# Will this change to a Trainium2 kernel pass its check?

The kernel runs 3 model parts in a row (gpt2xl, stablelm, starcoder3) on the 8 cores of one Trainium2 chip. It is written with Tile and Bass and kept as a source tree under src/, which a build step joins into one file. The check builds it, runs it in the instruction-level simulator with the race detector on, and compares the outputs with a reference. The source before the change passes.

## The change

~~~diff
--- a/src/beside.py
+++ b/src/beside.py
@@ -19,6 +19,7 @@
     k.stream.issue(p.cache.value_load())
     yield from s("keys", p.cache.turn_and_load(range(6)))
     yield Until("down2")
-    k.stream.issue(*p.w3.o_loads(), after=p.finish2.sum.wait)
+    first, p.w_o3_last = p.w3.o_loads()
+    k.stream.issue(first, after=p.finish2.sum.wait)
     yield Mark("keys")
 
--- a/src/common/exchange.py
+++ b/src/common/exchange.py
@@ -25,11 +25,19 @@
         self.block = self.k.tc.collective(replica_groups=GROUPS, shared_outs=outs, sems=len(self.groups), stream=self.stream)
         self.cc = self.block.__enter__()
         self.totals, self.left = [0] * len(self.groups), [list(g) for g in self.groups]
+        self.triggers = [[] for _ in self.groups]
         return self
     def push(self, group, count):
         for move in self.left[group][:count]:
+            traced = self.k.nc.cur_bb.bb.instructions
+            before = len(traced)
             self.totals[group] += move.issue(self.cc, self.cc.sems[group])
+            self.triggers[group] += [one.name for one in traced[before:] if "RemoteDMABroadcast" in type(one).__name__]
         self.left[group] = self.left[group][count:]
+    def read_on_arrival(self, group, reader):
+        assert self.triggers[group]
+        for name in self.triggers[group]:
+            self.k.tc.declare_no_dep(reader.ins, name, reason="the arrivals cover this core's part")
     def send(self, group=0):
         self.push(group, len(self.left[group]))
         return self.cc.wait_inc(self.cc.sems[group], self.totals[group], acquire=[m.out for m in self.groups[group]])
--- a/src/filler.py
+++ b/src/filler.py
@@ -21,7 +21,7 @@
         yield from s("qkv1", qkv.project_qk(k, SECOND, att.qk, h, heads, (part,)))
     yield from order
     yield Mark("queries")
-    k.stream.issue(*p.w.up_loads(), *p.small.later_loads(), after=p.projection[0].sum.wait)
+    k.stream.issue(*p.w.up_loads(), *p.small.later_loads(), *p.w.down_loads(), after=p.projection[0].sum.wait)
     yield from s("max1", maxima.scores(SECOND.tiles, range(OWN_HEADS)))
     yield 0, 1200
     yield from s("max1", maxima.turn())
@@ -29,7 +29,7 @@
     yield Until("middle")
     p.w2 = load2.Weights(k)
     *first, two, dup, mixed = p.w2.in_loads()
-    k.stream.issue(*p.w.down_loads(), *first, after=p.norm2[0].wait)
+    k.stream.issue(*first)
     projection = p.projection[1]
     yield from s("mix1", attend.Mix(k, SECOND, heads, projection.place).run(lead=3))
     yield from s("proj1", projection.project(p.wo))
--- a/src/starcoder3/norm.py
+++ b/src/starcoder3/norm.py
@@ -37,9 +37,9 @@
             scale_shift(k, self.own[:, 16 + 4 * g : 20 + 4 * g, :], view[:, g : 16 : 4, :], *cols, temp[:, 0:BLOCKS, :])
     def moves(self):
         return [gather(self.every[:].rearrange("p r k n -> p r (k n)"), self.own[:].rearrange("p k n -> p (k n)"), "R p f -> S p R f")]
-    def pick(self):
+    def pick(self, exchange, group):
         self.k.nc.vector.memset(self.h[:, :, :, SEQS:PAD], 0.0)
         for r in range(2):
             source = self.every[:, r].rearrange("p k (s b) -> p k s b", b=SEQS)
-            self.k.nc.vector.tensor_copy(self.h[:, :, 4 * r : 4 * r + 4, 0:SEQS], source)
+            exchange.read_on_arrival(group, self.k.nc.vector.tensor_copy(self.h[:, :, 4 * r : 4 * r + 4, 0:SEQS], source))
 
--- a/src/starcoder3/out.py
+++ b/src/starcoder3/out.py
@@ -27,11 +27,12 @@
         out = self.k.outs[2][:, :].rearrange("s (r g c) -> s r g c", r=CORES, g=4)
         for g in range(4):
             queues[g % len(queues)].dma_start(out[:, :, g, :], self.out[g * SLOT : g * SLOT + B])
-def project(k, every, w, small, x, y):
+def project(k, share, exchange, group, w, small, x, y):
     nc = k.nc
     mix = k.arena.tile("mix3_t", [PARTS, HEADS, SLOT], BF16)
     nc.vector.memset(mix[:, :, B:SLOT], 0.0)
-    nc.vector.tensor_copy(mix[:, :, 0:B].rearrange("p h (r b) -> p r h b", r=CORES), every[:])
+    copy = nc.vector.tensor_copy(mix[:, :, 0:B].rearrange("p h (r b) -> p r h b", r=CORES), share.every[:])
+    exchange.read_on_arrival(group, copy)
     terms = [(mix[:, h, :], w.out_rows(h)) for h in range(HEADS)] + [(small.ones[:], small.row(IN, QC))]
     ps = k.column_tiles.run(terms, OUT_COL, [mix, *w.w_out, small.ones, small.bias])
     nc.vector.tensor_tensor(y[:], ps[:, 0:OUT_COL], x[:], ALU.add)
--- a/src/tail.py
+++ b/src/tail.py
@@ -26,12 +26,13 @@
     yield Urgent(2)
     yield from s("norm3", p.finish2.add())
     yield from s("norm3", p.norm3.run(p.finish2.y, small))
-    exchange.send(1)
+    wait = exchange.send(1)
     exchange.send(2)
     yield Until("keys")
+    k.stream.issue(p.w_o3_last, after=wait)
     p.residual3.load(p.finish2.every)
     yield 0, EXCHANGE
-    p.norm3.pick()
+    p.norm3.pick(exchange, 1)
     yield from s("qkv3", tail.projection.run(p.w3, p.norm3.h, small.rows3))
     wait = exchange.send(tail.queries)
     p.finish2.write(k.nc.sync, wait)
@@ -45,7 +46,7 @@
     exchange.send(tail.mix)
     yield from pause(0.3 * EXCHANGE)
     with k.nc.named_scope("out3"):
-        out3.project(k, tail.share.every, p.w3, small.rows3, p.residual3.x, tail.store.y)
+        out3.project(k, tail.share, exchange, tail.mix, p.w3, small.rows3, p.residual3.x, tail.store.y)
     exchange.send(tail.out)
     tail.store.write(k.nc.sync, k.nc.scalar)
     yield Until("rows")
~~~

## Review

The diff moves calls of k.stream.issue, splits p.w3.o_loads, and adds read_on_arrival with declare_no_dep in src/common/exchange.py. Which lines of src define and use issue, o_loads, down_loads, pick, send and declare_no_dep?

~~~text
$ grep -rnE 'stream\.|class Stream|def issue|o_loads|down_loads|\.pick\(|exchange\.send|\.push\(|declare_no_dep|Until\(|Mark\(' src
src/starcoder3/cache.py:16:        self.k.stream.issue(Load([raw], [(raw[:], self._source("k_past", pair))]), after=after)
src/starcoder3/load.py:23:    def o_loads(self):
src/chain.py:25:    yield Until("keys24")
src/chain.py:28:    yield Mark("projected")
src/chain.py:43:    yield Mark("middle")
src/chain.py:46:    yield Until("parts1")
src/chain.py:54:    middle.exchange.send(middle.rows)
src/chain.py:55:    yield Until("rows1")
src/chain.py:62:    k.stream.issue(*p.w3.in_loads())
src/chain.py:65:    yield Until("up1")
src/chain.py:68:    yield Mark("tail")
src/chain.py:70:    yield Mark("gate2")
src/beside.py:11:    yield Mark("keys24")
src/beside.py:13:    yield Until("projected")
src/beside.py:17:    yield Mark("own1")
src/beside.py:18:    yield Until("gate2")
src/beside.py:19:    k.stream.issue(p.cache.value_load())
src/beside.py:21:    yield Until("down2")
src/beside.py:22:    k.stream.issue(*p.w3.o_loads(), after=p.finish2.sum.wait)
src/beside.py:23:    yield Mark("keys")
src/filler.py:9:    yield Until("queries")
src/filler.py:12:    yield Mark("values")
src/filler.py:17:    yield Until("projected")
src/filler.py:23:    yield Mark("queries")
src/filler.py:24:    k.stream.issue(*p.w.up_loads(), *p.small.later_loads(), after=p.projection[0].sum.wait)
src/filler.py:28:    yield Until("values")
src/filler.py:29:    yield Until("middle")
src/filler.py:32:    k.stream.issue(*p.w.down_loads(), *first, after=p.norm2[0].wait)
src/filler.py:36:    k.stream.issue(two, dup, mixed, after=projection.sum.wait)
src/filler.py:39:    yield Mark("parts1")
src/filler.py:42:    yield Until("own1")
src/filler.py:46:    k.stream.issue(*p.w2.down_loads(), after=p.norm2[1].wait)
src/filler.py:47:    yield Mark("rows1")
src/filler.py:53:    yield Mark("up1")
src/filler.py:54:    yield Until("tail")
src/filler.py:58:    yield Until("scores3")
src/filler.py:62:    tail.exchange.send(tail.rows)
src/filler.py:63:    yield Mark("rows")
src/tail.py:24:    yield Mark("down2")
src/tail.py:29:    exchange.send(1)
(65 lines in all)
~~~

The grep showed src/tail.py:29 as exchange.send(1), Mark down2 at src/tail.py:24, and o_loads at src/starcoder3/load.py:23. It showed 40 of 65 lines, so not the class Stream. What does src/tail.py build as exchange, and what runs between the sends and the picks?

~~~text
$ cat -n src/tail.py | sed -n '1,60p'
1	from src.common.exchange import EXCHANGE, SUM, Exchange
2	from src.common.weave import Mark, Until, Urgent, pause
3	from src.gpt2xl.config import CHUNKS
4	from src.gpt2xl.finish import Finish
5	from src.starcoder3 import out as out3
6	from src.starcoder3 import qkv as qkv3
7	from src.starcoder3.attend import Attend
8	class Tail:
9	    def __init__(self, p):
10	        k = p.k
11	        self.projection = qkv3.Projection(k)
12	        self.new = qkv3.NewRows(k, self.projection.own)
13	        self.attend = Attend(k, p.pad, p.cache, self.new)
14	        self.share, self.store = out3.Share(k, self.attend.own), out3.Store(k)
15	        finish = p.last_finish = Finish(k, CHUNKS[1], p.own[1])
16	        self.exchange = add = Exchange(k, p.finish2.sum.moves(p.mlp2.part), p.norm3.moves(), p.finish2.store())
17	        self.queries, self.mix, self.out = (add.add(m) for m in (self.new.moves, self.share.moves, self.store.moves))
18	        p.finish2.sum.join(add, 0)
19	        finish.sum.join(add, add.add(finish.sum.moves(p.mlp[1].part)))
20	        self.rows = add.add(finish.store(0) + finish.store(1))
21	def run(p):
22	    k, s, small, tail = p.k, p.scoped, p.small, p.tail
23	    exchange = tail.exchange
24	    yield Mark("down2")
25	    yield from pause(SUM)
26	    yield Urgent(2)
27	    yield from s("norm3", p.finish2.add())
28	    yield from s("norm3", p.norm3.run(p.finish2.y, small))
29	    exchange.send(1)
30	    exchange.send(2)
31	    yield Until("keys")
32	    p.residual3.load(p.finish2.every)
33	    yield 0, EXCHANGE
34	    p.norm3.pick()
35	    yield from s("qkv3", tail.projection.run(p.w3, p.norm3.h, small.rows3))
36	    wait = exchange.send(tail.queries)
37	    p.finish2.write(k.nc.sync, wait)
38	    yield from pause(0.5 * EXCHANGE)
39	    with k.nc.named_scope("turn3"):
40	        qkv3.turn(k, tail.new, small.rows3, p.pad, p.cache.keys)
41	    steps = s("att3", tail.attend.run())
42	    yield next(steps)
43	    yield Mark("scores3")
44	    yield from steps
45	    exchange.send(tail.mix)
46	    yield from pause(0.3 * EXCHANGE)
47	    with k.nc.named_scope("out3"):
48	        out3.project(k, tail.share.every, p.w3, small.rows3, p.residual3.x, tail.store.y)
49	    exchange.send(tail.out)
50	    tail.store.write(k.nc.sync, k.nc.scalar)
51	    yield Until("rows")
52	    exchange.close()
~~~

The earlier grep pointed to o_loads at src/starcoder3/load.py:23, which the change splits into two names. How many loads does it return, into which tiles, and where are those tiles placed?

~~~text
$ cat -n src/starcoder3/load.py | sed -n '1,40p'
1	from src.common.stream import Load
2	from src.common.types import BF16, PARTS
3	from src.starcoder3.config import HD, HEADS, IN, KC, KT, QC, SLOT
4	class Weights:
5	    def __init__(self, k):
6	        self.k, tile = k, k.arena.tile
7	        self.w_in = [tile(f"w_in3_{i}", [PARTS, KT // 2, IN], BF16) for i in range(2)]
8	        self.w_out = [tile(f"w_o3_{i}", [PARTS, HEADS // 2, QC], BF16) for i in range(2)]
9	    def in_rows(self, kt):
10	        return self.w_in[kt // 12][:, kt % 12, :]
11	    def out_rows(self, h):
12	        return self.w_out[h // 12][:, h % 12, :]
13	    def _half(self, name, i):
14	        w = self.k.ins["starcoder3_" + name]
15	        rows = w.shape[0] // 2
16	        return w[i * rows : (i + 1) * rows, :].rearrange("(k p) c -> p k c", p=PARTS)
17	    def in_loads(self):
18	        out = []
19	        for i, t in enumerate(self.w_in):
20	            pairs = [(t[:, :, a : a + width], self._half(name, i)) for name, a, width in (("w_q", 0, QC), ("w_k", QC, KC), ("w_v", QC + KC, KC))]
21	            out.append(Load([t], pairs))
22	        return out
23	    def o_loads(self):
24	        return [Load([t], [(t[:], self._half("w_o", i))]) for i, t in enumerate(self.w_out)]
25	class Small:
26	    def __init__(self, k):
27	        tile = k.arena.tile
28	        self.k = k
29	        self.bias = tile("bias_rows", [1, 2 * QC + 2 * KC], BF16)
30	        self.ones = tile("ones_row", [1, SLOT], BF16)
31	        k.nc.gpsimd.memset(self.ones[:], 1.0)
32	        self.cs = tile("cos_sin", [PARTS, 2], BF16)
33	    def load(self):
34	        ins, at, pairs = self.k.ins, 0, []
35	        for name, width in (("b_q", QC), ("b_k", KC), ("b_v", KC), ("b_o", QC)):
36	            pairs.append((self.bias[:, at : at + width], ins["starcoder3_" + name][:].unsqueeze(0)))
37	            at += width
38	        for i, name in enumerate(("cos", "sin")):
39	            src = ins["starcoder3_" + name][0, :].unsqueeze(1)
40	            pairs += [(self.cs[a : a + HD // 2, i : i + 1], src) for a in (0, HD // 2)]
~~~

The grep gave no definition of the exchange, but the diff patches src/common/exchange.py near line 25. How are the totals, the semaphores, the acquire list and the groups set, and what does a move issue?

~~~text
$ cat -n src/common/exchange.py | sed -n '1,60p'
1	from src.common.types import CORES
2	GROUPS = [list(range(CORES))]
3	EXCHANGE = 10000
4	SUM = 9000
5	class Move:
6	    def __init__(self, form, out, src, pattern, **sizes):
7	        self.form, self.out, self.src, self.pattern = form, out, src, pattern
8	        self.sizes = dict(sizes)
9	        if form != "repeat":
10	            self.sizes["S"] = CORES
11	    def issue(self, cc, sem):
12	        return cc.remote_dma_broadcast_einops(self.out, self.src, remote_sem=sem, sizes=self.sizes or None, **{self.form: self.pattern})
13	def gather(out, src, pattern, **sizes):
14	    return Move("repeat", out, src, pattern, **sizes)
15	def scatter(out, src, pattern, **sizes):
16	    return Move("rearrange", out, src, pattern, **sizes)
17	class Exchange:
18	    def __init__(self, k, *groups, stream=None):
19	        self.k, self.stream, self.groups = k, stream, [list(g) for g in groups]
20	    def add(self, moves):
21	        self.groups.append(list(moves))
22	        return len(self.groups) - 1
23	    def open(self):
24	        outs = [m.out for g in self.groups for m in g]
25	        self.block = self.k.tc.collective(replica_groups=GROUPS, shared_outs=outs, sems=len(self.groups), stream=self.stream)
26	        self.cc = self.block.__enter__()
27	        self.totals, self.left = [0] * len(self.groups), [list(g) for g in self.groups]
28	        return self
29	    def push(self, group, count):
30	        for move in self.left[group][:count]:
31	            self.totals[group] += move.issue(self.cc, self.cc.sems[group])
32	        self.left[group] = self.left[group][count:]
33	    def send(self, group=0):
34	        self.push(group, len(self.left[group]))
35	        return self.cc.wait_inc(self.cc.sems[group], self.totals[group], acquire=[m.out for m in self.groups[group]])
36	    def close(self):
37	        assert not any(self.left)
38	        self.block.__exit__(None, None, None)
~~~

src/starcoder3/load.py:1 imports Load from src/common/stream.py, and o_loads at line 24 returns two Loads for w_o3_0 and w_o3_1, so the split fits. src/common/exchange.py:35 waits on a group's own semaphore. On which queues does issue put a Load, and what does after order?

~~~text
$ cat -n src/common/stream.py | sed -n '1,50p'
1	from src.common.order import hold
2	class Load:
3	    def __init__(self, tiles, pairs):
4	        self.tiles, self.pairs = tiles, pairs
5	class Stream:
6	    RING = 12
7	    def __init__(self, k):
8	        self.k = k
9	        self.ring = [k.tc.alloc_semaphore(f"stream{i}") for i in range(self.RING)]
10	        self.count = 0
11	    def issue(self, *loads, queue=None, after=None):
12	        for load in loads:
13	            sem = self.ring[self.count % self.RING]
14	            self.count += 1
15	            done = {(sem, 16 * len(load.pairs)): [t[:] for t in load.tiles]}
16	            with self.k.tc.tile_critical(name=f"stream{self.count}", done=done) as section:
17	                for dst, src in load.pairs:
18	                    (queue or self.k.nc.sync).dma_start(dst, src).then_inc(sem, 16)
19	            if after is not None:
20	                hold(self.k, section, after, "bulk loads keep off an exchange")
21	                after = None
~~~

The diff moves w_o3_1 and the down loads in time, and src/starcoder3/load.py:8 places w_o3 by k.arena.tile. Which lines of src place those names, or other names of weights, in the arena?

~~~text
$ grep -rnE 'w_o3|w_down|w_in3|mix3_t|w_out|w_up|def down_loads|def tile\(|class Arena' src
src/starcoder3/plan.py:12:        *[Item(f"w_in3_{i}", KT // 2 * IN, BF16, "up1", "qkv3") for i in range(2)],
src/starcoder3/plan.py:13:        *[Item(f"w_o3_{i}", HEADS // 2 * QC, BF16, "norm3", "out3") for i in range(2)],
src/starcoder3/plan.py:36:        Item("mix3_t", HEADS * SLOT, BF16, "out3", "out3"),
src/starcoder3/load.py:7:        self.w_in = [tile(f"w_in3_{i}", [PARTS, KT // 2, IN], BF16) for i in range(2)]
src/starcoder3/load.py:8:        self.w_out = [tile(f"w_o3_{i}", [PARTS, HEADS // 2, QC], BF16) for i in range(2)]
src/starcoder3/load.py:12:        return self.w_out[h // 12][:, h % 12, :]
src/starcoder3/load.py:24:        return [Load([t], [(t[:], self._half("w_o", i))]) for i, t in enumerate(self.w_out)]
src/starcoder3/out.py:32:    mix = k.arena.tile("mix3_t", [PARTS, HEADS, SLOT], BF16)
src/starcoder3/out.py:36:    ps = k.column_tiles.run(terms, OUT_COL, [mix, *w.w_out, small.ones, small.bias])
src/common/arena.py:36:class Arena:
src/common/arena.py:43:    def tile(self, name, shape, dtype):
src/gpt2xl/config.py:18:    "gpt2xl_w_up": (None, ALL),
src/gpt2xl/config.py:20:    "gpt2xl_w_down": (ALL, None),
src/gpt2xl/plan.py:36:        Item("w_up_tail", UP, BF16, "qkv0", "up1"),
src/gpt2xl/plan.py:37:        Item("w_down_last", D, BF16, "qkv0", "down1b"),
src/gpt2xl/plan.py:52:    out += [Item(f"w_up{b}", 4 * UP, BF16, "qkv0", "up1") for b in range(3)]
src/gpt2xl/plan.py:53:    out += [Item(f"w_down{i}", 2 * D, BF16, "qkv0", "down1b") for i in range(3)]
src/gpt2xl/load.py:46:        self.up = [tile(f"w_up{b}", [PARTS, 4, UP], BF16) for b in range(BLOCKS)]
src/gpt2xl/load.py:47:        self.up_tail = tile("w_up_tail", [PARTS, UP], BF16)
src/gpt2xl/load.py:48:        self.down = [tile(f"w_down{i}", [PARTS, 2, D], BF16) for i in range(3)]
src/gpt2xl/load.py:49:        self.down_last = tile("w_down_last", [PARTS, D], BF16)
src/gpt2xl/load.py:58:        w = self.k.ins["gpt2xl_w_up"][:, :].rearrange("(g c) n -> c g n", g=4)
src/gpt2xl/load.py:60:        tail = self.k.ins["gpt2xl_w_up"][:, :].rearrange("(g c) n -> g c n", g=4)[:, COL - TAIL : COL, :]
src/gpt2xl/load.py:63:    def down_loads(self):
src/gpt2xl/load.py:64:        w, out = self.k.ins["gpt2xl_w_down"], []
src/stablelm/config.py:19:    "stablelm_w_up": (None, ALL),
src/stablelm/config.py:20:    "stablelm_w_down": (ALL, None),
src/stablelm/plan.py:27:    out += [Item(f"w_down2_{i}", 3 * D, BF16, "up1", "down2") for i in range(2)]
src/stablelm/load.py:10:        self.down = [tile(f"w_down2_{i}", [PARTS, 3, D], BF16) for i in range(2)]
src/stablelm/load.py:16:        ws = [self.k.ins["stablelm_" + n] for n in ("w_gate", "w_up")]
src/stablelm/load.py:30:    def down_loads(self):
src/stablelm/load.py:31:        w, out = self.k.ins["stablelm_w_down"], []
~~~

The diff adds a call of declare_no_dep to src/common/exchange.py, which uses tc.collective in line 25 and wait_inc in line 35. What do the libraries say of declare_no_dep and its reach, and where is it and the collective's trigger defined?

~~~text
$ grep -rnE 'def declare_no_dep|def collective|def wait_inc|def remote_dma_broadcast_einops|RemoteDMABroadcast|def remote_dma_broadcast|no_dep' lib/concourse
(library or docs, not printed)
~~~

The library grep pointed to lib/concourse/tile_rust.pyi 707 for declare_no_dep and lib/concourse/tile.py 952 for the broadcast; src/common/stream.py:13 reuses 12 semaphores. Which lines show whether cur_bb.bb.instructions is a live list, and what done, a named no-dep and a remote wait mean?

~~~text
$ grep -rnE 'cur_bb\.bb\.instructions|traced = |declare_no_dep\(|done: dict|done=|def tile_critical|def instructions|instructions: (list|Any)' lib/concourse/tile.py
(library or docs, not printed)
~~~

The grep pointed to lib/concourse/tile.py 1717, where a block's instructions are taken, but did not show whether the list is live, nor done. The earlier grep put the broadcast at lines 952 and 1006. Is the trigger traced at once, how is it named, and does it count this core's own part?

~~~text
$ cat -n lib/concourse/tile.py | sed -n '952,1031p'
(library or docs, not printed)
~~~

lib/concourse/tile.py 989-1009 traces the trigger at once on gpsimd and returns the instruction's increment, but those lines do not settle self-counting or list copying. src/common/stream.py:15 gives done counts on a reused ring semaphore. What do the docs say of done, of overlapping counts, and of declare_no_dep?

~~~text
$ grep -rnE 'done=|`done`|tile_critical|declare_no_dep|remote_sem_inc|its own part|including itself|arrival' docs
(library or docs, not printed)
~~~

The grep pointed to docs/trainium-docs/programming-models/02-tile.md: line 147 lets sections share a semaphore, and line 327 warns that a declare_no_dep from or onto a tile's write (in PSUM also a read) may take waits off other accesses too, and off the tile that occupies the memory afterwards. Self-counting stayed open. Do the following lines order a second section that reuses a ring semaphore before the first is done?

~~~text
$ cat -n docs/trainium-docs/programming-models/02-tile.md | sed -n '138,168p'
(library or docs, not printed)
~~~

Line 157 of 02-tile.md answers it for a semaphore listed in done=: its increment waits for the earlier section's count, which closes the ring of src/common/stream.py:13. Line 327 leaves the dropped edge open. The earlier grep put declare_no_dep at lib/concourse/tile_rust.pyi 707 and 717. Do its lines accept a name after tracing, and how far does the removal reach?

~~~text
$ cat -n lib/concourse/tile_rust.pyi | sed -n '690,768p'
(library or docs, not printed)
~~~

lib/concourse/tile_rust.pyi 706-715 answer the question in part: to_inst may be a name, while the reach of the removal is not shown. The risks still open include that reach, self-counting of arrivals, the live instruction list and the body of hold. Does the check on the changed kernel pass, and if not, which of these fires?

## Verdict

1. The change loads w_down earlier and w_o3_1 later, drops the hold before the first w_down load, and removes the edges from three reader copies (two in norm3.pick, one in out3.project) to the triggers of their groups.
2. Memory: src/gpt2xl/plan.py 36-37 and 52-53 start w_down with w_up at qkv0, so the early load is inside its lifetime. src/starcoder3/plan.py:13 keeps w_o3 from norm3 to out3, which includes the later load. Closed.
3. Ring: for the semaphores that src/common/stream.py 13-15 reuses, 02-tile.md line 157 makes an increment of a semaphore listed in done= wait for the previous section's count. Closed against a semaphore race.
4. Hold: stream.py 19-20 gives only that bulk loads keep off an exchange as its reason. The w_o3_1 hold follows exchange.send(1), traced before it; Mark keys follows the assignment of p.w_o3_last. A cycle is unlikely; the body of hold was not read.
5. Reader: before the change it had both the trigger edge and the wait of src/common/exchange.py:35. With the edge gone, that wait remains: it announces the group's whole total on the group's own semaphore and acquires every output of the group. Self-counting was not shown and is likely.
6. The weightiest risk is 02-tile.md line 327: a declare_no_dep from or onto a tile's write may also cost other accesses, and whichever tile takes over the memory, their waits. The next occupants were not read, so this stays open; the reader itself likely still orders them after the arrivals. The live list is likewise open. Weighed together, passing is likely.

Forecast: passes.

## The check

~~~text
tile_stack_gpt2xl_stablelm_starcoder3.py: 47 modules, 2159 lines
Relative error of output 0 in the simulator: 4.044e-03
Relative error of output 1 in the simulator: 5.682e-03
Relative error of output 2 in the simulator: 6.318e-03
1 passed
~~~

## What the pass rests on

The check passed with errors of 4.044e-03, 5.682e-03 and 6.318e-03, so no open risk fired; it does not show which line protects the changed readers. The grep put wait_inc at lib/concourse/tile.py 727. What does acquire order there, and what does it refuse if a reader precedes the wait?

~~~text
$ cat -n lib/concourse/tile.py | sed -n '727,806p'
(library or docs, not printed)
~~~

Lines 739-741 of lib/concourse/tile.py answer it: where the peers wrote a buffer named in acquire=, what this core reads or writes there later is held until the arrivals; the lines show no refusal of an earlier reader. The wait for tail.mix is moved behind the copy in out3.project, with trigger and count kept. Does the run then stop at that copy, and with which message?

The copy in out3.project no longer has an edge to the trigger that sends tail.mix. It is safe because exchange.send announces the whole total and acquires share.every before the copy is traced, so the copy waits for all eight parts. Sending first and announcing the arrivals only after out3.project takes that order away from the copy. The copy should then read share.every before the parts have landed, so the simulator likely meets bytes that share.every has not yet received.

~~~diff
--- a/src/tail.py
+++ b/src/tail.py
@@ -43,10 +43,11 @@
     yield next(steps)
     yield Mark("scores3")
     yield from steps
-    exchange.send(tail.mix)
+    exchange.push(tail.mix, len(exchange.left[tail.mix]))
     yield from pause(0.3 * EXCHANGE)
     with k.nc.named_scope("out3"):
         out3.project(k, tail.share, exchange, tail.mix, p.w3, small.rows3, p.residual3.x, tail.store.y)
+    exchange.send(tail.mix)
     exchange.send(tail.out)
     tail.store.write(k.nc.sync, k.nc.scalar)
     yield Until("rows")
~~~

The build accepts the kernel. The run likely stops at the tensor_copy of share.every in src/starcoder3/out.py with a bad read of uninitialized or conflicting bytes; a RaceCondition on the same tile is the less likely outcome.

~~~text
tile_stack_gpt2xl_stablelm_starcoder3.py: 47 modules, 2160 lines
E   concourse.bass_interp.WorkerRaceCondition: Worker process crashed during simulation: 1 (exit code 1), 2 (exit code 1), 3 (exit code 1), 4 (exit code 1), 5 (exit code 1), 6 (exit code 1), 7 (exit code 1), 8 (exit code 1)
E   Worker 1 raised bass_rust.RaceCondition: Multi-core race on mix3_every_2247: prior op issued by core 0, current op issued by core 0 (detected on core 0)
E   READ(mix3_every_2247) without proper synchronization with prior op WRITE(mix3_every_2247) that updates collective_5_88 to 66, but this READ only waited on collective_5_88 >= 64.
E   Prior Instruction I-3324 :  PL RemoteDMABroadcastHostgenTriggerAnt wait:S[DVE_88]>=287 out=[dt.bfloat16@mix3_every_2247_set:[[576, 128], [1, 576]]] in=[dt.bfloat16@mix3_own_2246_set:[[72, 128], [1, 72]]] contiguous_bytes=144 remote_sem=119 remote_sem_name=collective_5_88 local_sem_update=SyncUpdate(sync_type='semaphore', id=126, ant_name='DMAHOSTGEN0_88', update_mode='sem-add-imm', update_value=16, update_reg=None) src_stride_d=0 src_stride_i=262144 src_stride_j=0 dst_stride_s=144 dst_stride_i=262144 dst_stride_j=0 dim_i=128 dim_j=1 dst_shared=False cce=0 cce_dtype=0 replica_group_size=8 port_peer_only=False  layer=timed_kernel
E   Current Instruction I-3328 : DVE TensorCopy out=[dt.bfloat16@mix3_t_3326_set:[[768, 128], [3, 8], [32, 24], [1, 3]]] in=[dt.bfloat16@mix3_every_2247_set:[[576, 128], [1, 576]]]  update:S[DVE_88]+=2 layer=timed_kernel/out3
E   Prior WRITE AP: PhysicalAccessPattern(ap=[[576, 128], [1, 72]], offset=0, dtype=dt.bfloat16, dynamic_ap_info=None, memref='mix3_every_2247', memsetref='mix3_every_2247_set', shape_register=None, bass_ap=None)
E   Current READ AP: PhysicalAccessPattern(ap=[[576, 128], [1, 576]], offset=0, dtype=dt.bfloat16, dynamic_ap_info=None, memref='mix3_every_2247', memsetref='mix3_every_2247_set', shape_register=None, bass_ap=None)
E   Shadow view of prior WRITE:2614
E   Shadow view of current READ:2616
E   Prior Instruction Traceback:
E     File "test_sim_stack_gpt2xl_stablelm_starcoder3.py", line 1161, in test_tile_stack_gpt2xl_stablelm_starcoder3
E       _rtest()
E     File "test_sim_stack_gpt2xl_stablelm_starcoder3.py", line 867, in test_tile_stack_gpt2xl_stablelm_starcoder3
E       _ret = tile_stack_gpt2xl_stablelm_starcoder3_kernel(tc, ins, outs)
E     File "src/main.py:14, in tile_stack_gpt2xl_stablelm_starcoder3_kernel
E       schedule__run(k)
E     File "src/schedule.py:7, in schedule__run
E       common_weave__interleave(chain__run(p), filler__run(p), beside__run(p), filler__values(p))
E     File "src/common/weave.py:46, in common_weave__interleave
E       step = common_weave__turn(pick, marks)
E     File "src/common/weave.py:20, in common_weave__turn
E       step = next(thread["stage"], None)
E     File "src/chain.py:74, in chain__run
E       yield from tail__run(p)
E     File "src/tail.py:46, in tail__run
E       exchange.push(tail.mix, len(exchange.left[tail.mix]))
E     File "src/common/exchange.py:34, in push
E       self.totals[group] += move.issue(self.cc, self.cc.sems[group])
E     File "src/common/exchange.py:12, in issue
E       return cc.remote_dma_broadcast_einops(self.out, self.src, remote_sem=sem, sizes=self.sizes or None, **{self.form: self.pattern})
E     File "concourse/tile.py", line 989, in remote_dma_broadcast_einops
E     File "concourse/bass.py", line 830, in remote_dma_broadcast_einops
E   Current Instruction Traceback:
E     File "test_sim_stack_gpt2xl_stablelm_starcoder3.py", line 1161, in test_tile_stack_gpt2xl_stablelm_starcoder3
E       _rtest()
E     File "test_sim_stack_gpt2xl_stablelm_starcoder3.py", line 867, in test_tile_stack_gpt2xl_stablelm_starcoder3
E       _ret = tile_stack_gpt2xl_stablelm_starcoder3_kernel(tc, ins, outs)
E     File "src/main.py:14, in tile_stack_gpt2xl_stablelm_starcoder3_kernel
...
E     File "src/starcoder3/out.py:34, in starcoder3_out__project
E       copy = nc.vector.tensor_copy(mix[:, :, 0:starcoder3_config__B].rearrange("p h (r b) -> p r h b", r=common_types__CORES), share.every[:])
E   caused by RuntimeError: in instruction I-3328: OpDebugInfo(OpDebugInfoData { op_name: None, tensorizer_id: None, filename: Some("tile_stack_gpt2xl_stablelm_starcoder3.py"), lineno: Some(1241), bass_funcname: Some("starcoder3_out__project"), kernel_name: Some("test_tile_stack_gpt2xl_stablelm_starcoder3:timed_kernel/out3"), 
E   (The other workers' errors are in this exception's `raised`, and on stderr.)
1 failed
~~~

## Why

In src/tail.py, exchange.send(tail.mix) precedes out3.project, and its wait_inc acquires share.every; the changed kernel passed with the copy's trigger edge removed. With the trigger first and that wait behind the copy, worker 1 raised RaceCondition at the tensor_copy in src/starcoder3/out.py: core 0's own broadcast into mix3_every updates collective_5_88 to 66, and the read had only waited for 64. The runs do not isolate norm3.pick, the moved loads, the dropped hold, or the moved wait with the edge kept.

The try's forecast ranked a bad read above a race; the printed error is the race detector's.

To carry away: the copy of share.every held, with or without declare_no_dep onto its trigger, where the wait acquiring it was traced before it, and raced where that wait came after it with declare_no_dep in place.

Read before the verdict: src/tail.py:1-60, src/starcoder3/load.py:1-40, src/common/exchange.py:1-60, src/common/stream.py:1-50, lib/concourse/tile.py:952-1031, docs/trainium-docs/programming-models/02-tile.md:138-168, lib/concourse/tile_rust.pyi:690-768.
